# Will this change to a Trainium2 kernel pass its check?

The kernel runs 3 model parts in a row (swinl, fnetl, tinyllama) on the 8 cores of one Trainium2 chip. It is written with Tile and Bass and kept as a source tree under src/, which a build step joins into one file. The check builds it, runs it in the instruction-level simulator with the race detector on, and compares the outputs with a reference. The source before the change passes.

## The change

~~~diff
--- a/src/schedule.py
+++ b/src/schedule.py
@@ -29,6 +29,10 @@
         tinyllama(k)
         k.close(done, stores.arrivals(k))
     stores.run(k, outs)
+def marker(k, name, *after):
+    i = k.n_mark = getattr(k, "n_mark", -1) + 1
+    k.exchange.send("mk_" + name, k.t["mk_got"][:, :, 2 * i : 2 * i + 2].rearrange("p r c -> p r c"), k.t["mk"][:, :], *after, repeat="R p c -> S p R c")
+    k.sent.append(k.at["mk_" + name])
 def hot(k, name="w_up1"):
     return k.t[name][:].rearrange("p k c -> p (k c)")[:, :512]
 def start(k):
@@ -43,6 +47,9 @@
         tiny_loads.stream_down(k),
     ):
         k.stream.add(loads)
+    nc.gpsimd.remote_dma_hostgen_rebase()
+    k.at["mk"] = k.pool.mark(nc.gpsimd.memset(k.t["mk"][:], 0.0))
+    marker(k, "start", k.at["mk"])
     nc.scalar.preload_act_table(ACT.Exp)
     swinl_loads.small(k)
     k.stream.until("w_k1")
@@ -59,11 +66,12 @@
     warm(k, 8, 7, t["ident"], 128)
     consts.reversal(k)
     k.at["v_ones"] = k.pool.mark(nc.gpsimd.memset(t["v"][:, :, :, 32:33], 1.0))
-    nc.gpsimd.remote_dma_hostgen_rebase()
     ln_in.transposed(k)
     consts.windows(k)
     consts.small(k, fnetl_config.EPS)
     k.rank_pool = nc.gpsimd.partition_id()
+    marker(k, "w_k1", k.at["w_k1"])
+    marker(k, "w_v1", k.at["w_v1"])
 def second_loads(k):
     k.sp.wait(k.at["s2"])
     k.stream.until("w_dn1")
@@ -74,8 +82,14 @@
     attention.run(k, lambda: second_loads(k))
     k.exchange.send("x_got", k.t["x_got"][:], k.t["x_own"][:], k.at["x_own"], rearrange="R (S b) f -> S (R b) f")
     nc.scalar.preload_act_table(ACT.Gelu_apprx_tanh)
+    marker(k, "w_o", k.at["w_o"])
+    marker(k, "w_dn1", k.at["w_dn1"])
     fnetl_loads.channels(k, "sin_d", k.pool_side, k.rank_pool)
     k.stream.pieces(4, k.at["mix_got2_sent"], k.at["x_got_sent"])
+    marker(k, "cos_d", k.at["cos_d"])
+    marker(k, "sin_d", k.at["sin_d"])
+    marker(k, "sin_t", k.at["sin_t"])
+    marker(k, "w_up2", k.at["w_up2"])
     consts.one_hot(k, 7)
     tables.spread(k, 2)
     consts.mean8(k, 3)
@@ -102,6 +116,7 @@
     warm(k, 8, 7, hot(k))
     mlp.up(k, "c", (4, 5, 6))
     mlp.down_channels(k, (0, 1, 7))
+    marker(k, "w_dn2", k.at["w_dn2"])
     fourier.begin(k)
     mlp.up(k, "d", (4, 5, 6))
     tables.transpose(k, (0, 1, 7))
@@ -158,6 +173,7 @@
     inputs.scale(k, 6)
     for i in range(3):
         mlp.reduce(k, i, k.at["z"])
+    marker(k, "w_up3_3", k.at["w_up33"])
 def tinyllama(k):
     gate_up.matmuls(k, range(4))
     inputs.rows(k, 2)
@@ -166,6 +182,7 @@
     gate_up.matmuls(k, range(4, 8))
     fnetl_mlp.down(k, 1, 0, 6, (k.act, k.act))
     fnetl_mlp.send(k, 1)
+    marker(k, "w_dn3", k.at["w_dn3_3"])
     mlp.finish_d(k, k.at["y0c0"], k.at["y0c1"])
     mlp.send_rows(k, k.at["y0c1"], k.at["y0d"])
     mlp.up(k, "e", (2, 3, 6))
--- a/src/tinyllama/plan.py
+++ b/src/tinyllama/plan.py
@@ -9,6 +9,8 @@
     ("rms_own", "w_dft", 32320, [128, 2], F32),
     ("rms", "w_dft", 32352, [128, 2], F32),
     ("square", "w_dft", 32384, [128, 128], BF16),
+    ("mk_got", "x2", 16384, [1, 8, 32], BF16),
+    ("mk", "const", 7520, [1, 2], BF16),
     ("zT", "w_dft", 17408, [128, 8, 128], BF16),
     ("hT3", "w_dft", 0, [128, 16, 128], BF16),
     ("th", "w_dft", 4096, [128, 704], F32),
~~~

## Review

The diff adds calls to k.exchange.send with a new name mk_*, appends to k.sent, and places mk_got over x2 and mk in const. Starting from the names in the diff: where are exchange, sent, rebase and the tiles x2 and const set and used in src/?

~~~text
$ grep -rnE 'exchange|\.sent\b|hostgen|"x2"|"const"|_sent"' src
src/swinl/mix.py:13:    k.exchange.send(f"mix_got{m}", t["mix_got"][:, m], t["mix"][:, m], k.at[f"mix{m}"], rearrange="R (S b) i c -> S (R b) i c")
src/swinl/ln_mid.py:50:        k.exchange.send(f"h2{batch}g{i}", out, src[:, lo:hi, :].rearrange("p k c -> p (k c)"), ready, *after, repeat="R p c -> S p R c")
src/swinl/ln_mid.py:60:    k.exchange.send("x1o", t["x1o"][:], t["x1c"][80:128, :], k.at["x1c0"], k.at["x1c1"], rearrange="R (a b) (S c) -> S (R b) a c", sizes={"a": 3, "S": 8})
src/swinl/mlp.py:60:            k.exchange.send(f"redc{j // 2}", dst, src, done[-2:], rearrange="R (S b) f -> S (R b) f")
src/swinl/mlp.py:63:    k.exchange.send(f"redd{i}", k.t["reds"][16 * g : 16 * g + 16, :], k.t["partd"][:, i, :], *after, reduce="R (S b) f -> S b f", op=OP.add)
src/swinl/mlp.py:64:    k.sent.append(k.at[f"redd{i}"])
src/swinl/mlp.py:66:    k.dve.wait(k.at["x1b"], *(k.at[f"redd{i}_sent"] for i in range(3)), *after)
src/swinl/mlp.py:71:    k.exchange.send(f"rede{i}", dst, src, k.at[f"parte{i}"], rearrange="R (S b) f -> S (R b) f")
src/swinl/mlp.py:102:    k.exchange.send("y0e", k.t["y0ge"][:], k.t["y0"][:32, :], *after, repeat="R (g b) c -> S (R b) g c", sizes={"g": 2})
src/swinl/plan.py:11:    ("colb", "const", 1152, [128, 48], BF16),
src/swinl/plan.py:12:    ("rows", "const", 1248, [6, 128], BF16),
src/swinl/plan.py:13:    ("cols", "const", 1504, [128, 60], F32),
src/swinl/plan.py:14:    ("b_o", "const", 1760, [1, 768], BF16),
src/swinl/plan.py:15:    ("b_dn1", "const", 3296, [1, 768], BF16),
src/swinl/plan.py:16:    ("st1", "const", 4832, [128, 2, 12], F32),
src/swinl/plan.py:17:    ("mv1", "const", 4928, [128, 2, 4], F32),
src/swinl/plan.py:18:    ("mx", "const", 4960, [128, 6, 4], F32),
src/swinl/plan.py:19:    ("rs", "const", 5056, [128, 3, 8], F32),
src/swinl/plan.py:20:    ("st2", "const", 5152, [128, 12], F32),
src/swinl/plan.py:21:    ("mv2", "const", 5216, [128, 4], F32),
src/swinl/plan.py:36:    ("x1", "x2", 0, [128, 768], F32),
src/swinl/plan.py:37:    ("xn2", "x2", 3072, [128, 768], BF16),
src/swinl/plan.py:38:    ("y0", "x2", 4608, [128, 768], BF16),
src/swinl/plan.py:39:    ("h2c", "x2", 6144, [128, 6, 48], BF16),
src/swinl/plan.py:40:    ("h2d", "x2", 6720, [128, 6, 48], BF16),
src/swinl/plan.py:41:    ("h2e", "x2", 7296, [128, 6, 32], BF16),
src/swinl/plan.py:52:    ("hide", "x2", 21856, [128, 3, 2, 128], BF16),
src/schedule.py:62:    nc.gpsimd.remote_dma_hostgen_rebase()
src/schedule.py:75:    k.exchange.send("x_got", k.t["x_got"][:], k.t["x_own"][:], k.at["x_own"], rearrange="R (S b) f -> S (R b) f")
src/schedule.py:78:    k.stream.pieces(4, k.at["mix_got2_sent"], k.at["x_got_sent"])
src/schedule.py:100:    k.stream.pieces(2, k.at["h2cg"], k.at["x1_1"], *(k.at[f"mix_got{m}_sent"] for m in range(3)))
src/schedule.py:153:    k.stream.until("w_dn3_3", k.at["z_sent"])
src/common/arena.py:3:    "const": 7680,
src/common/arena.py:11:    "x2": 27488,
src/common/consts.py:3:    ("ident", "const", 0, [128, 128], BF16),
src/common/consts.py:4:    ("wsel", "const", 256, [128, 256], BF16),
src/common/consts.py:5:    ("wsel12", "const", 5344, [96, 84], BF16),
src/common/consts.py:6:    ("eighth", "x2", 16128, [128, 128], BF16),
src/common/consts.py:7:    ("flip", "const", 768, [128, 32], BF16),
src/common/consts.py:8:    ("ones", "const", 832, [1, 128], BF16),
(77 lines in all)
~~~

The grep showed k.exchange.send as the call in the diff, k.sent.append at src/swinl/mlp.py:64, arena size x2 27488 and eighth at x2 16128 with shape [128, 128] BF16, which spans 256 bytes to 16384. The file name of the exchange class was not among the 40 printed lines. Following the import at the head of the schedule: what does src/schedule.py order before and after the early markers, and where does k.sent come up?

~~~text
$ cat -n src/schedule.py | sed -n '1,80p'
1	from src import stores
2	from src.common import consts
3	from src.common.kernel import Kernel
4	from src.common.types import ACT
5	from src.common.warm import warm
6	from src.fnetl import config as fnetl_config
7	from src.fnetl import fourier
8	from src.fnetl import loads as fnetl_loads
9	from src.fnetl import mlp as fnetl_mlp
10	from src.fnetl import plan as fnetl_plan
11	from src.fnetl import tables, tokens
12	from src.swinl import attention, ln_in, ln_mid
13	from src.swinl import loads as swinl_loads
14	from src.swinl import mix, mlp, oproj
15	from src.swinl import plan as swinl_plan
16	from src.tinyllama import down, gate_up, inputs
17	from src.tinyllama import loads as tiny_loads
18	from src.tinyllama import plan as tiny_plan
19	def run(tc, ins, outs):
20	    k = Kernel(tc, ins)
21	    k.put_dram(swinl_plan.DRAM)
22	    for plan in (consts.PLAN, swinl_plan.PLAN, fnetl_plan.PLAN, tiny_plan.PLAN):
23	        k.put(plan)
24	    done = {}
25	    with tc.tile_critical(name="stack", done=done):
26	        start(k)
27	        swinl(k)
28	        fnetl(k)
29	        tinyllama(k)
30	        k.close(done, stores.arrivals(k))
31	    stores.run(k, outs)
32	def hot(k, name="w_up1"):
33	    return k.t[name][:].rearrange("p k c -> p (k c)")[:, :512]
34	def start(k):
35	    nc, t = k.nc, k.t
36	    for loads in (
37	        swinl_loads.stream(k),
38	        swinl_loads.stream_out(k),
39	        swinl_loads.stream_mlp(k),
40	        fnetl_loads.stream_tables(k),
41	        fnetl_loads.stream(k),
42	        tiny_loads.stream_gate_up(k),
43	        tiny_loads.stream_down(k),
44	    ):
45	        k.stream.add(loads)
46	    nc.scalar.preload_act_table(ACT.Exp)
47	    swinl_loads.small(k)
48	    k.stream.until("w_k1")
49	    swinl_loads.tables(k, k.sp_side, 1, 2)
50	    swinl_loads.small_late(k)
51	    fnetl_loads.small(k)
52	    tiny_loads.small(k)
53	    k.stream.until("w_v1")
54	    consts.first(k)
55	    k.pe.wait(k.at["ident"])
56	    warm(k, 46, 7, t["ident"], 128)
57	    ln_in.normalize(k)
58	    ln_in.columns(k)
59	    warm(k, 8, 7, t["ident"], 128)
60	    consts.reversal(k)
61	    k.at["v_ones"] = k.pool.mark(nc.gpsimd.memset(t["v"][:, :, :, 32:33], 1.0))
62	    nc.gpsimd.remote_dma_hostgen_rebase()
63	    ln_in.transposed(k)
64	    consts.windows(k)
65	    consts.small(k, fnetl_config.EPS)
66	    k.rank_pool = nc.gpsimd.partition_id()
67	def second_loads(k):
68	    k.sp.wait(k.at["s2"])
69	    k.stream.until("w_dn1")
70	    swinl_loads.block(k, k.rank_pool, k.at["s2"])
71	    fnetl_loads.channels(k, "cos_d", k.pool_side, k.rank_pool)
72	def swinl(k):
73	    nc = k.nc
74	    attention.run(k, lambda: second_loads(k))
75	    k.exchange.send("x_got", k.t["x_got"][:], k.t["x_own"][:], k.at["x_own"], rearrange="R (S b) f -> S (R b) f")
76	    nc.scalar.preload_act_table(ACT.Gelu_apprx_tanh)
77	    fnetl_loads.channels(k, "sin_d", k.pool_side, k.rank_pool)
78	    k.stream.pieces(4, k.at["mix_got2_sent"], k.at["x_got_sent"])
79	    consts.one_hot(k, 7)
80	    tables.spread(k, 2)
~~~

Those lines showed the order around the early markers: k.rank_pool is set at src/schedule.py:66, and lines 68-71 and 77-78 feed loads and waits; they did not show any reader of k.sent. From the import at src/schedule.py:3: how does src/common/kernel.py build k.exchange, k.sent, k.pool, k.at and close?

~~~text
$ cat -n src/common/kernel.py | sed -n '1,75p'
1	from src.common.arena import Arena
2	from src.common.exchange import Exchange
3	from src.common.lanes import Lane
4	from src.common.stream import Side, Stream
5	class Kernel:
6	    def __init__(self, tc, ins):
7	        self.tc, self.nc, self.ins = tc, tc.nc, ins
8	        nc = tc.nc
9	        self.pe, self.act, self.dve = Lane(tc, nc.tensor, "pe"), Lane(tc, nc.scalar, "act"), Lane(tc, nc.vector, "dve")
10	        self.pool, self.sp = Lane(tc, nc.gpsimd, "pool"), Lane(tc, nc.sync, "sp")
11	        self.arena = Arena(nc)
12	        self.t, self.dram, self.at, self.sent = {}, {}, {}, []
13	        self.bank_free = {b: () for b in range(8)}
14	        self.stream, self.exchange = Stream(self), Exchange(self)
15	        self.act_side, self.pool_side, self.sp_side = Side(self, self.act, "aside"), Side(self, self.pool, "pside"), Side(self, self.sp, "sside")
16	    def put(self, plan):
17	        for name, zone, offset, shape, dtype in plan:
18	            self.t[name] = self.arena.put(name, zone, offset, shape, dtype)
19	    def put_dram(self, plan):
20	        for name, shape, dtype in plan:
21	            self.dram[name] = self.nc.dram_tensor(name, list(shape), dtype)
22	    def take(self, *banks):
23	        for b in banks:
24	            self.pe.wait(*self.bank_free[b])
25	    def give(self, marks, *banks):
26	        for b in banks:
27	            self.bank_free[b] = tuple(marks)
28	    def close(self, done, early):
29	        for sem, n in self.sent:
30	            self.pool.wait((sem, n))
31	        self.pool.mark(self.nc.gpsimd.memset(self.t["tiny"][:, 2:3], 0.0))
32	        early = dict(early)
33	        for name in list(early):
34	            for other in self.arena.aliases(name) if name in self.t else ():
35	                early.setdefault(other, early[name])
36	        rest = [self.arena.psum[:]] + [t[:] for n, t in self.t.items() if n not in early]
37	        for lane in (self.pe, self.act, self.dve, self.pool):
38	            done[lane.sem, lane.n] = list(rest)
39	        for name, marks in early.items():
40	            for sem, n in marks:
41	                done.setdefault((sem, n), []).append(self.t[name][:] if name in self.t else self.dram[name][:, :])
~~~

The imports at src/schedule.py:1-18 show the common package, and the first grep cut off before the exchange class. Following the call k.exchange.send in the diff: which file defines it, and which lines of src/common carry its semaphores?

~~~text
$ grep -rnE 'class |def |remote|sem' src/common
src/common/norm.py:2:def stats(k, st, chunks, *after):
src/common/norm.py:7:def finish(k, st, mv, eps, m):
src/common/norm.py:13:def rsqrt(k, out, x, *after):
src/common/norm.py:17:def shift(k, mv, *after):
src/common/warm.py:1:def warm(k, n, bank, data, width=512):
src/common/arena.py:13:class Arena:
src/common/arena.py:14:    def __init__(self, nc):
src/common/arena.py:24:    def put(self, name, zone, offset, shape, dtype):
src/common/arena.py:32:    def aliases(self, name):
src/common/arena.py:35:    def bank(self, b, n=1, dtype=F32):
src/common/stream.py:4:class Stream:
src/common/stream.py:5:    def __init__(self, k):
src/common/stream.py:7:        self.ring = [k.tc.alloc_semaphore(f"load_{i}") for i in range(RING + HEAD)]
src/common/stream.py:8:    def add(self, loads):
src/common/stream.py:18:    def until(self, last, *after):
src/common/stream.py:22:    def pieces(self, n, *after):
src/common/stream.py:26:    def issue(self):
src/common/stream.py:38:class Side:
src/common/stream.py:39:    def __init__(self, k, lane, name):
src/common/stream.py:41:    def load(self, parts, *after):
src/common/stream.py:42:        sem = self.k.tc.alloc_semaphore(f"{self.name}_{self.n}")
src/common/stream.py:46:            self.lane.e.dma_start(out=dst, in_=src).then_inc(sem, 16)
src/common/stream.py:47:        return sem, 16 * len(parts)
src/common/lanes.py:1:class Lane:
src/common/lanes.py:2:    def __init__(self, tc, engine, name):
src/common/lanes.py:3:        self.e, self.sem, self.n, self.seen = engine, tc.alloc_semaphore(f"{name}_lane"), 0, {}
src/common/lanes.py:4:    def mark(self, inst):
src/common/lanes.py:5:        inst.then_inc(self.sem, 1)
src/common/lanes.py:7:        return self.sem, self.n
src/common/lanes.py:8:    def wait(self, *marks):
src/common/lanes.py:13:            sem, n = m
src/common/lanes.py:14:            if self.seen.get(sem.num, 0) < n:
src/common/lanes.py:15:                self.e.wait_ge(sem, n)
src/common/lanes.py:16:                self.seen[sem.num] = n
src/common/lanes.py:17:    def then(self, inst):
src/common/lanes.py:21:def copy(k, lane, dst, src):
src/common/consts.py:19:def diagonal(k, out, step, base, value=1.0):
src/common/consts.py:21:def first(k):
src/common/consts.py:28:def reversal(k):
src/common/consts.py:33:def windows(k):
(68 lines in all)
~~~

src/common/kernel.py:28-31 answered that close waits on the pool lane for each entry of k.sent, then marks a memset; the grep of src/common showed at lanes.py:14-15 that a wait is emitted when the count seen is below the one asked for, so an equal or higher count drops it, but the class Exchange was not among its printed lines. From the import at src/common/kernel.py:2: which semaphores and engine does Exchange.send use for each send?

~~~text
$ cat -n src/common/exchange.py | sed -n '1,50p'
1	class Exchange:
2	    def __init__(self, k):
3	        self.k, self.n = k, 0
4	    def send(self, name, dst, src, *after, **form):
5	        k, tc = self.k, self.k.tc
6	        got, sent = tc.alloc_semaphore(f"got_{self.n}", fresh=True), tc.alloc_semaphore(f"sent_{self.n}")
7	        self.n += 1
8	        k.pool.wait(*after)
9	        i = k.nc.gpsimd.remote_dma_broadcast_einops(dst, src, remote_sem=got, local_sem=sent, **form)
10	        k.at[name] = got, i.ins.remote_sem_inc()
11	        k.at[name + "_sent"] = sent, k.nc.gpsimd.remote_dma_broadcast_local_sem_inc
12	        k.sent.append(k.at[name + "_sent"])
~~~

exchange.py:4-12 answered that each send takes two semaphores, got with fresh=True and sent, waits on pool, and appends the sent mark; 12 markers in the diff add 24 allocations. The hazards opened: mk_got's 512 bytes at x2 16384-16896 and mk at const 7520-7524 against other tiles, remote writes into mk_got, pool waits blocking later pool work, and semaphore reuse. From the zones in the diff's plan lines: which plan entries lie in x2 and const beyond the cut list?

~~~text
$ grep -rnE '"(x2|const)", [0-9]+, |"x2": |"const": ' src
src/swinl/plan.py:11:    ("colb", "const", 1152, [128, 48], BF16),
src/swinl/plan.py:12:    ("rows", "const", 1248, [6, 128], BF16),
src/swinl/plan.py:13:    ("cols", "const", 1504, [128, 60], F32),
src/swinl/plan.py:14:    ("b_o", "const", 1760, [1, 768], BF16),
src/swinl/plan.py:15:    ("b_dn1", "const", 3296, [1, 768], BF16),
src/swinl/plan.py:16:    ("st1", "const", 4832, [128, 2, 12], F32),
src/swinl/plan.py:17:    ("mv1", "const", 4928, [128, 2, 4], F32),
src/swinl/plan.py:18:    ("mx", "const", 4960, [128, 6, 4], F32),
src/swinl/plan.py:19:    ("rs", "const", 5056, [128, 3, 8], F32),
src/swinl/plan.py:20:    ("st2", "const", 5152, [128, 12], F32),
src/swinl/plan.py:21:    ("mv2", "const", 5216, [128, 4], F32),
src/swinl/plan.py:36:    ("x1", "x2", 0, [128, 768], F32),
src/swinl/plan.py:37:    ("xn2", "x2", 3072, [128, 768], BF16),
src/swinl/plan.py:38:    ("y0", "x2", 4608, [128, 768], BF16),
src/swinl/plan.py:39:    ("h2c", "x2", 6144, [128, 6, 48], BF16),
src/swinl/plan.py:40:    ("h2d", "x2", 6720, [128, 6, 48], BF16),
src/swinl/plan.py:41:    ("h2e", "x2", 7296, [128, 6, 32], BF16),
src/swinl/plan.py:52:    ("hide", "x2", 21856, [128, 3, 2, 128], BF16),
src/common/arena.py:3:    "const": 7680,
src/common/arena.py:11:    "x2": 27488,
src/common/consts.py:3:    ("ident", "const", 0, [128, 128], BF16),
src/common/consts.py:4:    ("wsel", "const", 256, [128, 256], BF16),
src/common/consts.py:5:    ("wsel12", "const", 5344, [96, 84], BF16),
src/common/consts.py:6:    ("eighth", "x2", 16128, [128, 128], BF16),
src/common/consts.py:7:    ("flip", "const", 768, [128, 32], BF16),
src/common/consts.py:8:    ("ones", "const", 832, [1, 128], BF16),
src/common/consts.py:9:    ("neg_half", "const", 1088, [128, 2], F32),
src/common/consts.py:10:    ("tiny", "const", 1120, [128, 8], F32),
src/common/consts.py:11:    ("ones_f", "const", 6112, [1, 128], F32),
src/common/consts.py:12:    ("eps_row", "const", 6624, [1, 4], F32),
src/common/consts.py:13:    ("mean8", "const", 6656, [128, 128], F32),
src/common/consts.py:14:    ("dev8", "const", 5600, [128, 128], F32),
src/common/consts.py:15:    ("mod16", "x2", 16896, [16, 128], BF16),
src/common/consts.py:16:    ("mod12", "x2", 17152, [12, 96], BF16),
src/common/consts.py:17:    ("blk8", "x2", 17408, [8, 128], BF16),
src/tinyllama/plan.py:6:    ("g_rows", "const", 7168, [16, 128], BF16),
src/tinyllama/plan.py:7:    ("g_col", "const", 7424, [128, 16], F32),
src/tinyllama/plan.py:8:    ("ms", "const", 7488, [128, 8], F32),
src/tinyllama/plan.py:17:    ("part3", "x2", 23392, [128, 2048], BF16),
src/tinyllama/plan.py:20:    ("red3", "x2", 17760, [96, 2048], BF16),
(45 lines in all)
~~~

The 40 lines put mk at const 7520, just past ms (7488 + 32), and mk_got at 16384-16896 between the end of eighth (16128 + 256) and mod16 at 16896; five of the 45 lines were cut. The other hazard lies in the waits on load marks such as k.at["w_k1"]. From the allocation at src/common/stream.py:7 in the earlier listing: does the ring give each load semaphore one DMA at a time, and what does issue wait on?

~~~text
$ cat -n src/common/stream.py | sed -n '1,48p'
1	RING = 4
2	HEAD = 10
3	PIECE = 4096
4	class Stream:
5	    def __init__(self, k):
6	        self.k, self.n, self.queue, self.begun = k, 0, [], []
7	        self.ring = [k.tc.alloc_semaphore(f"load_{i}") for i in range(RING + HEAD)]
8	    def add(self, loads):
9	        for name, dst, src in loads:
10	            rows = dst.shape[1] if len(dst.shape) == 3 else 1
11	            step = rows
12	            while step > 1 and 2 * step * dst.shape[-1] > PIECE:
13	                step = -(-step // 2)
14	            for lo in range(0, rows, step):
15	                hi = min(lo + step, rows)
16	                part = (dst, src) if rows == 1 else (dst[:, lo:hi, :], src[:, lo:hi, :])
17	                self.queue.append((name if hi == rows else None, *part))
18	    def until(self, last, *after):
19	        self.k.sp.wait(*after)
20	        while self.issue() != last:
21	            pass
22	    def pieces(self, n, *after):
23	        self.k.sp.wait(*after)
24	        for _ in range(n):
25	            self.issue()
26	    def issue(self):
27	        k = self.k
28	        name, dst, src = self.queue.pop(0)
29	        i, turn = (RING + self.n, 0) if self.n < HEAD else ((self.n - HEAD) % RING, (self.n - HEAD) // RING)
30	        self.n += 1
31	        if turn:
32	            k.sp.wait((self.ring[i], 16 * turn))
33	        k.nc.sync.dma_start(out=dst, in_=src).then_inc(self.ring[i], 16)
34	        self.begun.append((self.ring[i], 16 * (turn + 1)))
35	        if name:
36	            k.at[name], self.begun = self.begun, []
37	        return name
38	class Side:
39	    def __init__(self, k, lane, name):
40	        self.k, self.lane, self.name, self.n = k, lane, name, 0
41	    def load(self, parts, *after):
42	        sem = self.k.tc.alloc_semaphore(f"{self.name}_{self.n}")
43	        self.n += 1
44	        self.lane.wait(*after)
45	        for dst, src in parts:
46	            self.lane.e.dma_start(out=dst, in_=src).then_inc(sem, 16)
47	        return sem, 16 * len(parts)
~~~

stream.py:31-34 answered that a ring semaphore is reissued after its previous count, so one DMA is in flight per semaphore, and line 36 stores a list of marks. Open now: the earlier rebase, the number of outstanding broadcasts, and fresh semaphores. From src/schedule.py:62 and exchange.py:6 and 9: where do the libraries limit hostgen rings, remote broadcasts or fresh semaphores?

~~~text
$ grep -rnE 'hostgen|def remote_dma_broadcast|fresh\b|[Oo]ut of semaphores|no free semaphore|def alloc_semaphore|queue_depth|ring (capacity|size|slots)' lib/concourse
(library or docs, not printed)
~~~

The grep pointed to lib/concourse/tile_rust.pyi:734-749, which speaks of fresh semaphore ids and how many can still be taken, and to bass.py:811-855 for the broadcast; it showed no number of fresh ids. Following exchange.py:6: what does fresh=True require of the ids that 12 more sends take?

~~~text
$ cat -n lib/concourse/tile_rust.pyi | sed -n '730,772p'
(library or docs, not printed)
~~~

The lines read gave no number of ids, so the id count stays open. Turning to the marks the markers name and the five cut lines: which lines set w_up2, sin_t, sin_d, w_dn2, w_up33, and which x2 entries start below 16896 in the uncut plans?

~~~text
$ grep -rnE '"x2", (7[89]|[89]|1[0-6])[0-9]*,|"x2", (7[89]|[89]|1[0-9])[0-9][0-9]+|stream\.(until|pieces)|def stream|\("(w_|sin_t)[a-z]*[0-9]?"|f"w_up|w_up33|w_up3|at\["(sin_t|w_up2|w_dn2|sin_d|cos_d|w_o|w_dn1)|yield' src
src/swinl/mlp.py:33:    k.pe.wait(k.at["w_dn1"], *(k.at[f"hid{batch}{m}"] for m in range(HIDDEN_TILES)))
src/swinl/mlp.py:46:    k.pe.wait(k.at["w_dn1"], *(k.at[f"hidc{m}"] for m in range(HIDDEN_TILES)))
src/swinl/plan.py:4:    ("w_q", "w_in", 0, [128, 6, 384], BF16),
src/swinl/plan.py:5:    ("w_k", "w_in", 4608, [128, 6, 384], BF16),
src/swinl/plan.py:6:    ("w_v", "w_in", 9216, [128, 6, 384], BF16),
src/swinl/plan.py:8:    ("w_o", "w_o", 0, [128, 6, 768], BF16),
src/swinl/plan.py:9:    ("w_up1", "w_mlp1", 0, [128, 6, 384], BF16),
src/swinl/plan.py:10:    ("w_dn1", "w_mlp1", 4608, [128, 3, 768], BF16),
src/swinl/loads.py:7:def stream(k):
src/swinl/loads.py:15:def stream_out(k):
src/swinl/loads.py:16:    return [("w_o", k.t["w_o"][:], tiled(k.ins["swinl_w_o"]))]
src/swinl/loads.py:17:def stream_mlp(k):
src/swinl/loads.py:19:    return [("w_up1", t["w_up1"][:], runs(ins["swinl_w_up"])), ("w_dn1", t["w_dn1"][:], runs(ins["swinl_w_down"]))]
src/swinl/oproj.py:9:    k.pe.wait(k.at["w_o"], k.at[f"mixT{m}"])
src/schedule.py:48:    k.stream.until("w_k1")
src/schedule.py:53:    k.stream.until("w_v1")
src/schedule.py:69:    k.stream.until("w_dn1")
src/schedule.py:78:    k.stream.pieces(4, k.at["mix_got2_sent"], k.at["x_got_sent"])
src/schedule.py:100:    k.stream.pieces(2, k.at["h2cg"], k.at["x1_1"], *(k.at[f"mix_got{m}_sent"] for m in range(3)))
src/schedule.py:111:    k.stream.pieces(1, k.at["redc2"])
src/schedule.py:127:    k.stream.pieces(3, k.at["yf2"])
src/schedule.py:135:    k.stream.pieces(5, k.at["xT2"])
src/schedule.py:143:    k.stream.pieces(2, k.at["red2_2"])
src/schedule.py:153:    k.stream.until("w_dn3_3", k.at["z_sent"])
src/common/consts.py:6:    ("eighth", "x2", 16128, [128, 128], BF16),
src/common/consts.py:15:    ("mod16", "x2", 16896, [16, 128], BF16),
src/common/consts.py:16:    ("mod12", "x2", 17152, [12, 96], BF16),
src/common/consts.py:17:    ("blk8", "x2", 17408, [8, 128], BF16),
src/tinyllama/plan.py:3:    ("w_gate", "w_l3", 0, [128, 16, 704], BF16),
src/tinyllama/plan.py:4:    ("w_up3", "w_l3", 22528, [128, 16, 704], BF16),
src/tinyllama/plan.py:5:    ("w_dn3", "w_l3", 45056, [128, 6, 2048], BF16),
src/tinyllama/plan.py:20:    ("red3", "x2", 17760, [96, 2048], BF16),
src/tinyllama/loads.py:2:def stream_down(k):
src/tinyllama/loads.py:7:def stream_gate_up(k):
src/tinyllama/loads.py:10:        for name, src in (("w_gate", "tinyllama_w_gate"), ("w_up3", "tinyllama_w_up")):
src/tinyllama/gate_up.py:12:        k.pe.wait(k.at[f"hT3_{kt}"], k.at[f"w_gate{kt // 4}"], k.at[f"w_up3{kt // 4}"])
src/tinyllama/gate_up.py:15:            for b, w in zip(BANKS[c], ("w_gate", "w_up3")):
src/fnetl/tables.py:5:    k.pe.wait(k.at["cos_t"], k.at["sin_t"], k.at["ident"])
src/fnetl/mlp.py:7:    k.pe.wait(k.at["w_up2"], *(k.at[f"xT{a}"] for a in range(lo, hi)))
src/fnetl/mlp.py:23:    k.pe.wait(k.at["w_dn2"])
(48 lines in all)
~~~

Those lines showed each pieces(n) of the schedule, but the lines for the w_up2, sin_t and w_dn2 loads and the fnetl x2 entries were not among them, while src/tinyllama/loads.py:10 names w_up3; gate_up.py:12 reads k.at under w_up3 with a digit, so w_up33 is a name of that form. The open questions: does pieces(4) at src/schedule.py:78 reach w_up2, and does an fnetl tile span x2 16384-16896?

~~~text
$ grep -rnE '"x2", |w_up2|w_dn2|sin_t|cos_t|sin_d|cos_d|stream|at\[|channels|runs|tiled' src/fnetl
src/fnetl/tokens.py:11:    k.pe.wait(k.at["xrow"], k.at["consts"], k.at["mean8"], k.at["eps_row"])
src/fnetl/tokens.py:18:    k.pe.wait(k.at[f"x1hi{a}"], k.at[f"x1lo{a}"], k.at["rows2"])
src/fnetl/tokens.py:26:    k.pe.wait(k.at[name])
src/fnetl/tokens.py:29:    k.at[f"v_{name}"] = k.pe.mark(inst)
src/fnetl/tokens.py:36:        k.dve.wait(k.at[f"v_{name}"], k.at["gains"])
src/fnetl/tokens.py:74:    k.dve.wait(m, k.at[f"x1hi{a}"])
src/fnetl/tokens.py:75:    k.at[f"x1lo{a}"] = k.dve.mark(nc.vector.tensor_tensor(out=t["x1lo"][:, a, :], in0=t["x1f"][:, a, :], in1=t["x1hi"][:, a, :], op=OP.subtract))
src/fnetl/tokens.py:88:    k.exchange.send(f"y1g{a}", dst, k.t["y1o"][:, a, :], k.at[f"y1o{a}"], *after, repeat="R (h b) c -> S (R b) h c", sizes={"h": 8})
src/fnetl/tables.py:5:    k.pe.wait(k.at["cos_t"], k.at["sin_t"], k.at["ident"])
src/fnetl/tables.py:19:        k.at[f"tT{a}"] = lane.mark(inst)
src/fnetl/tables.py:20:        k.give([k.at[f"tT{a}"]], b)
src/fnetl/tables.py:24:    k.pe.wait(k.at["rows2"], k.at["blk8"])
src/fnetl/tables.py:27:    k.at["gains"] = copy(k, k.act, t["gains"][:].rearrange("p i c -> p (i c)"), k.arena.bank(b))
src/fnetl/tables.py:28:    k.give([k.at["gains"]], b)
src/fnetl/tables.py:29:    k.dve.wait(k.at["rows2"])
src/fnetl/tables.py:30:    k.at["b_up2"] = k.dve.mark(nc.vector.tensor_copy(t["b_up2"][:], t["b_up2b"][:]))
src/fnetl/mlp.py:6:    w_up = t["w_up2"][:].rearrange("p k (c m) -> p k m c", m=4)
src/fnetl/mlp.py:7:    k.pe.wait(k.at["w_up2"], *(k.at[f"xT{a}"] for a in range(lo, hi)))
src/fnetl/mlp.py:15:        k.act.wait(k.pe.mark(inst), k.at["b_up2"])
src/fnetl/mlp.py:17:        k.at[f"hid2_{lo}_{m}"] = k.act.mark(nc.scalar.activation(dst, out, ACT.Gelu_apprx_tanh, bias=t["b_up2"][:, m : m + 1]))
src/fnetl/mlp.py:18:        k.give([k.at[f"hid2_{lo}_{m}"]], b)
src/fnetl/mlp.py:19:    k.at[f"up2_{lo}"] = k.at[f"hid2_{lo}_{HIDDEN_TILES - 1}"]
src/fnetl/mlp.py:23:    k.pe.wait(k.at["w_dn2"])
src/fnetl/mlp.py:26:        k.pe.wait(k.at[f"hid2_{lo}_{m}"])
src/fnetl/mlp.py:28:            inst = nc.tensor.matmul(k.arena.bank(b0 + n), lhsT=t["hid2"][:, m, a, :], rhs=t["w_dn2"][:, m, 512 * n : 512 * n + 512], start=m == 0, stop=m == 3)
src/fnetl/mlp.py:33:        lane.wait(last[n], k.at[f"yf{a}_sent"])
src/fnetl/mlp.py:36:    k.at[f"part2_{a}"] = done
src/fnetl/mlp.py:39:    k.exchange.send(f"red2_{a}", t["red2"][:, a, :], t["part2"][:, a, :], k.at[f"part2_{a}"], *after, rearrange="R (S b) f -> S (R b) f")
src/fnetl/plan.py:6:    ("rows2", "x2", 14848, [8, 5, 128], BF16),
src/fnetl/plan.py:7:    ("w_up2", "w_mlp2", 0, [128, 8, 512], BF16),
src/fnetl/plan.py:8:    ("w_dn2", "w_mlp2", 8192, [128, 4, 1024], BF16),
src/fnetl/plan.py:9:    ("gains", "x2", 13824, [128, 4, 128], BF16),
src/fnetl/plan.py:15:    ("xrow", "x2", 7680, [16, 3, 8, 128], BF16),
src/fnetl/loads.py:3:from src.swinl.loads import runs, tiled
src/fnetl/loads.py:4:def stream_tables(k):
src/fnetl/loads.py:5:    return [(name, k.t["t_rows"][:, j], tiled(k.ins["fnetl_" + name])) for j, name in enumerate(("cos_t", "sin_t"))]
src/fnetl/loads.py:6:def stream(k):
src/fnetl/loads.py:7:    return [("w_up2", k.t["w_up2"][:], tiled(k.ins["fnetl_w_m0up"])), ("w_dn2", k.t["w_dn2"][:], runs(k.ins["fnetl_w_m0down"]))]
src/fnetl/loads.py:8:def channels(k, name, side, rank):
src/fnetl/loads.py:9:    i = ("cos_d", "sin_d").index(name)
(53 lines in all)
~~~

The fnetl entries end rows2 at 16128 (14848 + 5*128*2), so no fnetl x2 tile reaches 16384; stream order is cos_t, sin_t, then w_up2, w_dn2, but whether pieces(4) ends w_up2 depends on t_rows, not yet printed. Following exchange.send, k.at and the const zone of mk: what shape has t_rows, how many sends exist, how do lanes treat lists, and does another const tile reach 7520?

~~~text
$ grep -rnE '"const", (5[5-9]|[67])|\("t_rows",|exchange\.send\(|isinstance|k\.at\[name\] =|k\.at\[f"w_[a-z0-9_]*\{|"(cos|sin)_d"|range\([0-9]\):$' src
src/swinl/mix.py:13:    k.exchange.send(f"mix_got{m}", t["mix_got"][:, m], t["mix"][:, m], k.at[f"mix{m}"], rearrange="R (S b) i c -> S (R b) i c")
src/swinl/mix.py:19:    for i in range(2):
src/swinl/mix.py:23:    for i in range(2):
src/swinl/ln_mid.py:8:    for n in range(2):
src/swinl/ln_mid.py:36:        for j in range(4):
src/swinl/ln_mid.py:50:        k.exchange.send(f"h2{batch}g{i}", out, src[:, lo:hi, :].rearrange("p k c -> p (k c)"), ready, *after, repeat="R p c -> S p R c")
src/swinl/ln_mid.py:54:    for n in range(2):
src/swinl/ln_mid.py:60:    k.exchange.send("x1o", t["x1o"][:], t["x1c"][80:128, :], k.at["x1c0"], k.at["x1c1"], rearrange="R (a b) (S c) -> S (R b) a c", sizes={"a": 3, "S": 8})
src/swinl/ln_mid.py:61:    for n in range(2):
src/swinl/mlp.py:48:    for j in range(6):
src/swinl/mlp.py:60:            k.exchange.send(f"redc{j // 2}", dst, src, done[-2:], rearrange="R (S b) f -> S (R b) f")
src/swinl/mlp.py:63:    k.exchange.send(f"redd{i}", k.t["reds"][16 * g : 16 * g + 16, :], k.t["partd"][:, i, :], *after, reduce="R (S b) f -> S b f", op=OP.add)
src/swinl/mlp.py:71:    k.exchange.send(f"rede{i}", dst, src, k.at[f"parte{i}"], rearrange="R (S b) f -> S (R b) f")
src/swinl/mlp.py:75:    for n in range(2):
src/swinl/mlp.py:77:        for g in range(2):
src/swinl/mlp.py:88:    for n in range(2):
src/swinl/mlp.py:90:        for a in range(3):
src/swinl/mlp.py:102:    k.exchange.send("y0e", k.t["y0ge"][:], k.t["y0"][:32, :], *after, repeat="R (g b) c -> S (R b) g c", sizes={"g": 2})
src/swinl/ln_in.py:24:    for i in range(2):
src/swinl/ln_in.py:37:    for i in range(2):
src/swinl/ln_in.py:39:        for kt in range(6):
src/swinl/ln_in.py:45:    for kt in range(4):
src/swinl/attention.py:13:    for j in range(2):
src/swinl/attention.py:16:        for c in range(4):
src/swinl/attention.py:24:    for j in range(2):
src/swinl/attention.py:26:        for slot in range(2):
src/swinl/attention.py:55:    for kt in range(2):
src/swinl/attention.py:56:        for slot in range(2):
src/swinl/attention.py:74:    for j in range(2):
src/swinl/attention.py:77:        for slot in range(2):
src/swinl/attention.py:78:            for kt in range(2):
src/swinl/qkv.py:15:    k.at[f"q_mm{m}"] = project(k, "w_q", m, k.arena.bank(bank)[:, :256], k.at[f"w_q{min(m, 1)}"])
src/swinl/qkv.py:28:    k.at[f"k_mm{m}"] = project(k, "w_k", m, k.arena.bank(bank)[:, :256], k.at[f"w_k{min(m, 1)}"])
src/swinl/qkv.py:38:    k.pe.wait(k.at[f"w_v{min(m, 1)}"], k.at["colb_in"], k.at["ones"])
src/swinl/qkv.py:41:    for kt in range(6):
src/swinl/qkv.py:42:        for i in range(2):
src/swinl/oproj.py:5:    for n in range(2):
src/swinl/oproj.py:10:    for n in range(2):
src/swinl/oproj.py:11:        for h in range(2):
src/swinl/oproj.py:24:    for n in range(2):
(124 lines in all)
~~~

The last lines showed that qkv.py waits on w_k and w_v with an index, the form of w_k1 and w_v1; they did not show the shape of t_rows, all the sends, list handling in lanes.py or the remaining const entries. Those points stay open with the semaphore id count. Does the changed kernel pass?

## Verdict

1. The change adds 12 four-byte broadcasts, each behind a pool wait, and moves the rebase ahead of the first one. Formerly the rebase stood at src/schedule.py:62, after the v_ones memset.
2. Memory: mk_got takes x2 16384-16896. rows2 ends at 14848+1280=16128, eighth at 16128+256=16384, and mod16 starts at 16896. mk at const 7520 follows ms (7488+32). Columns 2i to 2i+2 give each marker its own place. Two cut plan entries remain unseen, so const stays partly open.
3. Arrival: exchange.py:12 appends the sent mark, the marker appends the got mark, and kernel.py:28-31 waits for both on pool before the closing memset. mlp.py:63-64 does this for redd. The first marker waits for the memset of mk.
4. Load marks: stream.py:31-34 reissues a ring semaphore only after its earlier count, so one DMA at a time can meet it. A pool wait on such a count is met by its own load.
5. Blocking: pool now waits for loads. Waits use marks already emitted, so no cycle was found. w_up2 must be issued by pieces(4) at schedule.py:78; two tables and w_up2 in two pieces (8*512*2 bytes against 4096) fit if each table is one piece, likely but unread.
6. Weightiest risk: 24 more semaphores, 12 of them fresh. The lines read of tile_rust.pyi give no number, so this is open; enough ids are likely. Result: passes.

Forecast: passes.

## The check

~~~text
tile_stack_swinl_fnetl_tinyllama.py: 37 modules, 1602 lines
Relative error of output 0 in the simulator: 4.323e-03
Relative error of output 1 in the simulator: 5.455e-03
Relative error of output 2 in the simulator: 6.836e-03
1 passed
~~~

## What the pass rests on

The check passed with three outputs within 6.9e-03 relative error; the message did not show which wait carries it. The candidate guards are the k.sent.append of the arrival mark in marker, read at kernel.py:29-30, and the memset mark of mk. Following the fresh semaphores of exchange.py:6: what do the detector's pages say of a clear and of a remote increment nobody waited for?

~~~text
$ grep -rnE 'clear|unwaited|remote.*inc|SemaphoreRace' lib/concourse/race_detector.pyi
(library or docs, not printed)
~~~

The grep answered with one declaration alone, at race_detector.pyi:42, and said nothing of clears or of increments nobody waits for. The effect of dropping the arrival wait in close is still undecided. Following k.close and alloc_semaphore, whose stub says that the closing context clears and frees the semaphore, unless free_semaphores did so before, within a critical section: what do the docs say of semaphores that other cores increment and of the clear?

~~~text
$ grep -rnE 'SemaphoreRace|semaphore race|(cleared|clear|clears) .*(semaphore|increment|arriv)|(semaphore|increment|arriv).* (cleared|clear|clears)' docs
(library or docs, not printed)
~~~

The lines found did not settle how an unawaited arrival ends. The patch follows marker in src/schedule.py and src/common/kernel.py:28-31: with the arrival mark left out of k.sent, does the kernel still pass, or does the check report the clear of the arrival semaphore?

The append of the arrival mark to k.sent makes close wait on pool, at kernel.py:29-30, until the eight cores' marker values have landed in mk_got. Exchange.send appends its local sent mark alone, which speaks of this core's own sends and not of those arriving from others. Without the append, no line read waits for the arrivals, so the clear of each got semaphore at context close, named in tile_rust.pyi:735-736, is likely unordered with the remote increments, and the kernel should fail with a semaphore race.

~~~diff
--- a/src/schedule.py
+++ b/src/schedule.py
@@ -32,7 +32,6 @@
 def marker(k, name, *after):
     i = k.n_mark = getattr(k, "n_mark", -1) + 1
     k.exchange.send("mk_" + name, k.t["mk_got"][:, :, 2 * i : 2 * i + 2].rearrange("p r c -> p r c"), k.t["mk"][:, :], *after, repeat="R p c -> S p R c")
-    k.sent.append(k.at["mk_" + name])
 def hot(k, name="w_up1"):
     return k.t[name][:].rearrange("p k c -> p (k c)")[:, :512]
 def start(k):
~~~

The race detector likely stops the run with SemaphoreRace on a got semaphore of a marker, between a remote increment and the clear at the end; the build likely succeeds.

~~~text
tile_stack_swinl_fnetl_tinyllama.py: 37 modules, 1601 lines
E   concourse.bass_interp.WorkerRaceCondition: Worker process crashed during simulation: 1 (exit code 1), 2 (exit code 1), 3 (exit code 1), 4 (exit code 1), 5 (exit code 1), 6 (exit code 1), 8 (exit code 1)
E   Worker 1 raised bass_rust.SemaphoreRace: Pool (I-4124) clears semaphore 120:got_0 from 16 to 0 but is not ordered after these increments of it, which may then land after it:
E     core 0 (I-214) (incremented it to 2)
E     core 6 (I-214) (incremented it to 4)
E     core 2 (I-214) (incremented it to 6)
E     core 1 (I-214) (incremented it to 8)
E     core 4 (I-214) (incremented it to 10)
E     core 3 (I-214) (incremented it to 12)
E     core 7 (I-214) (incremented it to 14)
E     core 5 (I-214) (incremented it to 16)
E   (The other workers' errors are in this exception's `raised`, and on stderr.)
1 failed
~~~

## Why

In src/schedule.py, each marker appends its arrival mark to k.sent, and close in src/common/kernel.py, lines 29-30, calls pool.wait for each entry. Exchange.send itself appends only the local sent mark. With the marker's append the check passed. With that one line removed, worker 1 raised SemaphoreRace: Pool clears got_0, the arrival semaphore of the first send, from 16 to 0, not ordered after increments by eight cores, core 0 included. The runs do not isolate the placement of mk_got, the pool waits on load marks, the earlier rebase or the supply of semaphore ids. What held in these runs was a marker's arrival awaited in close through k.sent, where src/swinl/mlp.py:64 lists redd's arrival too; what failed was the clear of a marker's arrival semaphore once that entry was gone.

Read before the verdict: src/schedule.py:1-80, src/common/kernel.py:1-75, src/common/exchange.py:1-50, src/common/stream.py:1-48, lib/concourse/tile_rust.pyi:730-772.
